# Will this change to a Trainium2 kernel pass its check?

The kernel runs 3 model parts in a row (qwen306, citri, f5) on the 8 cores of one Trainium2 chip. It is written with Tile and Bass and kept as a source tree under src/, which a build step joins into one file. The check builds it, runs it in the instruction-level simulator with the race detector on, and compares the outputs with a reference. The source before the change passes.

## The change

~~~diff
--- a/src/citri/config.py
+++ b/src/citri/config.py
@@ -7,6 +7,6 @@
 B_AT = (74, 72)
 POSITIONS = 640
 EPS = 1e-6
-WARM = {"halo": 7, "gelu": 8, "gate": (5, 6)}
+WARM = {"halo": 7, "gelu": 8, "pool": 8, "gate": (5, 6)}
 EDGE = 52
 
--- a/src/citri/gate.py
+++ b/src/citri/gate.py
@@ -1,55 +1,42 @@
 from concourse import mybir
 from src.citri.halo import blank_outside
-from src.common.mm import blocks, chain, cols
+from src.citri.mix import y_of
+from src.common.mm import chain, cols
 from src.common.order import Section
 from src.common.warm import warm
 from src.f5 import setup as f5
-from src.citri.config import COLS, CT, HT, POSITIONS, WARM
+from src.citri.config import COLS, CT, POSITIONS, WARM
 ALU, ACT, AX = mybir.AluOpType, mybir.ActivationFunctionType, mybir.AxisListType
-def down(k, s, b, half):
-    t, n = k.t, COLS[b]
+def biased(k, s, b, half):
+    n = COLS[b]
     for i in range(3 * half, 3 * half + 3):
-        w = [k.stream.use(s, f"cdown{b}{j}")[0].t for j in range(3)]
-        m = chain(s, cols(k.arena.bank(half), i % 3, n), [(cols(blocks(w[kk // 4], 4)[:, kk % 4, :], i), t["hid"][:, kk, 0:n]) for kk in range(HT)])
-    return s.pe(m)
-def biased(k, s, b, half, done):
-    n = COLS[b]
-    s.act.need(done)
-    for i in range(3 * half, 3 * half + 3):
-        y = cols(k.arena.bank(half), i % 3, n)
-        m = s.act(k.nc.scalar.activation(k.t["yb"][:, i, 0:n], y, ACT.Identity, bias=k.consts.col(f"b_down{b}", i)))
-    s.ends_at(m, k.arena.psum[0])
-    return blank_outside(k, s, m, 3 * half) if b == 0 else m
-def gate(k, b, fill, during=None, behind=None):
+        m = s.act(k.nc.scalar.activation(k.t["yb"][:, i, 0:n], y_of(k, b, i, n), ACT.Identity, bias=k.consts.col(f"b_down{b}", i)))
+    s.ends_at(m, k.arena.psum[0], k.arena.psum[1])
+    return m
+def gate(k, b, fill, during, behind=None):
     nc, t, c, ar = k.nc, k.t, k.consts, k.arena
     n = COLS[b]
     with Section(k, f"citri_gate{b}") as s:
+        y = [biased(k, s, b, half) for half in range(2)]
+        s.sp.need(y[0])
+        k.stream.pump(s, fill)
+        half = s.dve(nc.vector.tensor_scalar(out=t["lsh"][:, b, :], in0=c.span(f"ls{b}"), scalar1=0.5, scalar2=None, op0=ALU.mult))
         if b == 0:
-            f5.silu_cond(k, s)
-        y0 = down(k, s, b, 0)
-        if during:
-            during(s)
+            y = [blank_outside(k, s, y[i], 3 * i) for i in range(2)]
+        keep = during(s)
+        warm(k, s, WARM["pool"], 4)
         total = m = s.dve(nc.vector.tensor_reduce(out=t["pool"][:], in_=t["parts"][:].rearrange("p r f -> p f r"), axis=AX.X, op=ALU.add))
         s.dve.need(m)
         m = s.dve(nc.vector.scalar_tensor_tensor(out=t["pool16"][:], in0=t["pool"][:], scalar=1.0 / POSITIONS, in1=c.span(f"b_down{b}"), op0=ALU.mult, op1=ALU.add))
-        half = s.dve(nc.vector.tensor_scalar(out=t["lsh"][:, b, :], in0=c.span(f"ls{b}"), scalar1=0.5, scalar2=None, op0=ALU.mult))
         w, _ = k.stream.use(s, f"cse{b}")
         s.pe.need(m)
         z = ar.bank(7)[0:96, 0:1]
         s.dve.need(s.pe(chain(s, z, [(cols(w.t, i, 96), t["pool16"][:, i : i + 1]) for i in range(CT)])))
         m = s.dve(nc.vector.tensor_scalar(out=t["z16"][0:96, :], in0=z, scalar1=c.col(f"b_sq{b}")[0:96, :], scalar2=0.0, op0=ALU.add, op1=ALU.max))
-        y = [biased(k, s, b, 0, y0)]
-        y1 = down(k, s, b, 1)
         s.pe.need(m)
         for i in range(CT):
             m = nc.tensor.matmul(ar.bank(7)[:, 8 + i : 9 + i], w.t[0:96, 576 + 128 * i : 704 + 128 * i], t["z16"][0:96, :], start=True, stop=True)
         last = s.pe(m)
-        for j in range(3):
-            k.stream.free(s, f"cdown{b}{j}", y1)
-        s.ends_at(y1, t["hid"])
-        s.sp.need(total)
-        k.stream.pump(s, fill)
-        mod = f5.modulate(k, s, 5, None) if b == 0 else None
         warm(k, s, WARM["gate"][b], 4)
         s.dve.need(last)
         ex = m = s.dve(nc.vector.tensor_tensor(out=t["gate"][:], in0=ar.bank(7)[:, 8:14], in1=c.span(f"b_ex{b}"), op=ALU.add))
@@ -57,12 +44,9 @@
         m = s.act(nc.scalar.activation(t["gate"][:], t["gate"][:], ACT.Tanh, scale=0.5))
         s.dve.need(m, half)
         m = s.dve(nc.vector.scalar_tensor_tensor(out=t["gate"][:], in0=t["gate"][:], scalar=1.0, in1=t["lsh"][:, b, :], op0=ALU.add, op1=ALU.mult))
-        s.dve.need(m)
+        s.dve.need(m, *y)
         for fine in (False, True) if b == 0 else (False,):
             for i in range(CT):
-                if i == 3 and not fine:
-                    y.append(biased(k, s, b, 1, y1))
-                s.dve.need(y[i // 3])
                 x = t["xc0"][:, i, 2 : 2 + n] if b == 0 else t["x1"][:, i, 2 : 2 + n]
                 out = t["x1"][:, i, 0:n] if fine else t[f"xc1{i}"][:, 0:n] if b == 0 else t["y1T"][:, i, :]
                 x1 = s.dve(nc.vector.scalar_tensor_tensor(out=out, in0=t["yb"][:, i, 0:n], scalar=t["gate"][:, i : i + 1], in1=x, op0=ALU.mult, op1=ALU.add))
@@ -70,8 +54,8 @@
                     s.ends_at(x1, t[f"xc1{i}"])
                 if behind:
                     behind(s, i, x1)
-        if b == 0:
-            s.ends_at(f5.keep(k, s, 5, mod), ar.psum[2])
+        if keep:
+            keep()
         k.stream.free(s, f"cse{b}", last)
         s.ends_at(ex, ar.psum[3])
         s.ends_at(x1, *(t[x] for x in ("pool", "pool16", "lsh", "z16", "gate", "yb", "x1")), c.cols[1], c.cols[2])
--- a/src/citri/mix.py
+++ b/src/citri/mix.py
@@ -11,10 +11,13 @@
     for i in range(10 * part, 10 * part + 10):
         m = s.dve(k.nc.vector.tensor_scalar(out=k.t[f"dg{b}"][:, i, :], in0=k.consts.ident[:], scalar1=k.consts.col(f"taps{b}", i), scalar2=None, op0=ALU.mult))
     s.ends_at(m, k.t[f"dg{b}"], k.consts.cols[1], k.consts.ident)
-def mix(k, b, fill, x):
-    block(k, b, fill)
+def mix(k, b, x):
+    block(k, b)
     x.all_gather((k.t["parts"][:], k.t["part"][:], "R p f -> S p R f"))
-def block(k, b, fill):
+def y_of(k, b, i, n):
+    at = (COLS[b] + 1) * (i // 3)
+    return k.arena.bank(i % 3)[:, at : at + n]
+def block(k, b):
     nc, t, c, ar = k.nc, k.t, k.consts, k.arena
     n, dg = COLS[b], k.t[f"dg{b}"]
     xc = [t[f"xc1{i}"] for i in range(CT)] if b else [t["xc0"][:, i, :] for i in range(CT)]
@@ -26,8 +29,6 @@
             own = own_columns(k, s)
             warm(k, s, WARM["halo"], 4)
             s.pe.need(own)
-            s.sp.need(own)
-            k.stream.pump(s, fill)
         wide = lambda i: c.cols16[:, tap + i : tap + i + 1].to_broadcast([128, 128])
         m = chain(s, ar.bank(2)[:, 0:n], [(wide(j * CT + i), xc[i][:, j : j + n]) for i in range(CT) for j in range(TAPS)])
         s.act.need(s.pe(m))
@@ -74,12 +75,15 @@
         s.ends_at(spreaded, ar.psum[1])
         up.append(s.pe(project(2, range(1, 4))))
         warm(k, s, WARM["gelu"], 7)
-        gelu, sums = [], []
+        gelu, summed = [], []
+        own = [(at, t["sums"][:, e]) for e, at in enumerate((slice(A_AT[b], A_AT[b] + 64), slice(B_AT[b], B_AT[b] + 16)))]
         def total(g):
+            four = slice(4 * g, 4 * g + 4)
             s.dve.need(gelu[g])
-            for e, (at, w0) in enumerate(((A_AT[b], 64), (B_AT[b], 16))):
-                m = s.dve(nc.vector.tensor_reduce(out=t["sums"][:, e, 4 * g : 4 * g + 4], in_=t["hid"][:, 4 * g : 4 * g + 4, at : at + w0], axis=AX.X, op=ALU.add))
-            sums.append(m)
+            for at, sums in own:
+                m = s.dve(nc.vector.tensor_reduce(out=sums[:, four], in_=t["hid"][:, four, at], axis=AX.X, op=ALU.add))
+            s.dve.need(m)
+            summed.append(s.dve(nc.vector.tensor_tensor(out=t["hid"][:, four, n], in0=own[0][1][:, four], in1=own[1][1][:, four], op=ALU.add)))
         for g in range(3):
             if g:
                 biased.append(bias(g))
@@ -96,24 +100,32 @@
                 total(g - 1)
         s.ends_at(m, t["rstd"], t["bias"])
         total(2)
-        s.dve.need(*sums)
-        m = s.dve(nc.vector.tensor_tensor(out=t["sums16"][:], in0=t["sums"][:, 0, :], in1=t["sums"][:, 1, :], op=ALU.add))
         downs = [k.stream.use(s, f"cdown{b}{j}") for j in range(3)]
-        s.pe.need(m, *[x for _, x in downs])
-        for i in range(CT):
-            pairs = [(cols(blocks(downs[kk // 4][0].t, 4)[:, kk % 4, :], i), t["sums16"][:, kk : kk + 1]) for kk in range(HT)]
-            m = chain(s, ar.bank(7)[:, i : i + 1], pairs)
-        s.dve.need(s.pe(m))
-        pooled = s.dve(nc.vector.tensor_copy(t["part"][:], ar.bank(7)[:, 0:CT]))
+        def down(i, k0=0, k1=HT):
+            for kk in range(k0, k1, 4):
+                s.pe.need(summed[kk // 4], downs[kk // 4][1])
+            pairs = [(cols(blocks(downs[kk // 4][0].t, 4)[:, kk % 4, :], i), t["hid"][:, kk, 0 : n + 1]) for kk in range(k0, k1)]
+            return chain(s, y_of(k, b, i, n + 1), pairs, first=not k0, more=k1 < HT)
+        for k0 in range(0, HT, 4):
+            for i in range(3):
+                down(i, k0, k0 + 4)
+        for i in range(3, CT):
+            m = down(i)
+        done = s.pe(m)
+        s.dve.need(done)
+        for bank, banks in ((ar.psum[0], 2), (ar.psum[1], 1)):
+            got = bank[:, 0 : 512 * banks].rearrange("p (a n) -> p a n", n=512)[:, :, n :: n + 1][:, :, 0:2]
+            out = t["part"][:].rearrange("p (h a) -> p a h", h=2)[:, 0:2] if banks == 2 else t["part"][:].rearrange("p (h a) -> p a h", h=2)[:, 2:3]
+            pooled = s.dve(nc.vector.tensor_copy(out, got))
         for j in range(3):
             k.stream.free(s, f"cup{b}{j}", up[j])
-            s.ends_at(pooled, downs[j][0].t)
+            k.stream.free(s, f"cdown{b}{j}", done)
         s.ends_at(conv, *(xc if b else [t["xc0"]]), dg, c.cols16)
         s.ends_at(sq[1], t["cen"])
         s.ends_at(cen[1], t["mean"])
         s.ends_at(up[2], t["h"], t["sq"])
-        s.ends_at(pooled, t["part"], t["sums"], t["sums16"], ar.psum[3])
-        s.ends_at(pooled, t["hid"])
+        s.ends_at(done, t["hid"])
+        s.ends_at(pooled, t["part"], t["sums"], *ar.psum)
         s.ends_at(h[1], c.cols[1])
         s.ends_at(biased[2], c.cols[2])
 
--- a/src/citri/plan.py
+++ b/src/citri/plan.py
@@ -15,11 +15,10 @@
     "mean": (15680, [P, 92], F32),
     "rstd": (10048, [P, 92], F32),
     "h": (70080, [P, 6, 94], BF16),
-    "hid": (71264, [P, 12, 92], BF16),
+    "hid": (71264, [P, 12, 94], BF16),
     "yb": (16384, [P, 6, 92], F32),
     "x1": (18592, [P, 6, 92], F32),
     "sums": (20800, [P, 3, 12], F32),
-    "sums16": (20960, [P, 12], BF16),
     "part": (20992, [P, 6], F32),
     "parts": (21024, [P, 8, 6], F32),
     "pool": (21216, [P, 6], F32),
--- a/src/f5/setup.py
+++ b/src/f5/setup.py
@@ -35,7 +35,6 @@
     s.ends_at(m, f["th"], f["sc16"], k.consts.cols[2])
 def modulate(k, s, bank, ready):
     f = k.f
-    s.pe.need(ready)
     w = [k.stream.use(s, f"fmod{j}") for j in range(2)]
     s.pe.need(*[loaded for _, loaded in w])
     for i in range(6):
@@ -45,11 +44,14 @@
         k.stream.free(s, f"fmod{j}", last)
     s.ends_at(last, f["sc16"])
     return last
-def keep(k, s, bank, done):
-    s.dve.need(done)
-    m = s.dve(k.nc.vector.tensor_tensor(out=k.f["modS"][:], in0=k.arena.bank(bank)[:, 0:6], in1=k.consts.span("f5_b_mod"), op=ALU.add))
-    s.ends_at(m, k.f["modS"], k.consts.cols[2])
-    return m
+def condition(k, s):
+    silu_cond(k, s)
+    done = modulate(k, s, 5, None)
+    def keep():
+        s.dve.need(done)
+        m = s.dve(k.nc.vector.tensor_tensor(out=k.f["modS"][:], in0=k.arena.bank(5)[:, 0:6], in1=k.consts.span("f5_b_mod"), op=ALU.add))
+        s.ends_at(m, k.f["modS"], k.consts.cols[2], k.arena.psum[2])
+    return keep
 def derived(k, s):
     nc, f, c = k.nc, k.f, k.consts
     for j, (scale, gate, bias) in enumerate(((SCALE_A, GATE_A, "f5_b_o"), (SCALE_M, GATE_M, "f5_b_down"))):
--- a/src/qwen306/mlp.py
+++ b/src/qwen306/mlp.py
@@ -91,7 +91,7 @@
         last = down(k, s, q["hidP"], prod, groups, keep)
         s.ends_at(last, q["hidP"], *(k.stream.items[f"down{j}"].t for j in range(GROUPS)))
     x.to_partner(*((q[f"partR{i}"][:], q[f"partS{i}"][:]) for i in range(2)))
-def finish(k):
+def finish(k, fill):
     nc, q, ar = k.nc, k.q, k.arena
     groups = (6, 0, 4), (7, 4, 6), (3, 6, 8)
     with Section(k, "qwen_down") as s:
@@ -108,6 +108,8 @@
             y.append(s.dve(nc.vector.tensor_tensor(out=flat(q["y0T"][:, c0:c1, :]), in0=acc, in1=flat(q["x2T"][:, c0:c1, :]), op=ALU.add)))
             s.ends_at(y[-1], ar.psum[bank // 2])
         last = down(k, s, q["hidO"], [None] * GROUPS, groups, output)
+        s.sp.need(y[-1])
+        k.stream.pump(s, fill)
         for j in range(GROUPS):
             k.stream.free(s, f"down{j}", last)
         for kk in range(KT):
--- a/src/schedule.py
+++ b/src/schedule.py
@@ -48,20 +48,20 @@
     qmlp.own_pass(k)
     with exchange(k, q["partR0"][:], q["partR1"][:], k.t["eA"][:], sems=3) as x:
         qmlp.partner_pass(k, x)
-        qmlp.finish(k)
+        qmlp.finish(k, "fwo0")
         halo.gather(k, x, 2)
 def citri(k):
     t, f = k.t, k.f
     with exchange(k, t["parts"][:]) as x:
-        mix(k, 0, "fqkv", x)
-    gate(k, 0, "fup1")
+        mix(k, 0, x)
+    gate(k, 0, "fup2", lambda s: setup.condition(k, s))
     mod = (f["mod"][:].rearrange("p (r f) -> p r f", r=8), f["modS"][:], "R p f -> S p R f")
     entry = [(f[f"hA{i}"][:].rearrange("p r k t -> p r (k t)"), f[f"hS{i}"][:].rearrange("p k t -> p (k t)"), "R p f -> S p R f") for i in range(2)]
     entry.append((f["rsA"][:], f["rsS"][:], "R p f -> S p R f"))
     with exchange(k, t["parts"][:], *(out for out, _, _ in (mod, *entry)), sems=5) as x:
         x.all_gather(mod, sem=1)
-        mix(k, 1, None, x)
-        gate(k, 1, "fup3", lambda s: setup.prepare(k, s), lambda s, i, ready: setup.mean(k, s, i, ready))
+        mix(k, 1, x)
+        gate(k, 1, "fdown0", lambda s: setup.prepare(k, s), lambda s, i, ready: setup.mean(k, s, i, ready))
         f5_attention.centre(k)
         x.gather_each(*entry[:2], sem=2)
         f5_attention.norm(k)
~~~

## Review

The diff makes f5/setup.py's condition pass None to modulate and drops the s.pe.need(ready) there, while gate now runs it through during(s). What do silu_cond and modulate read and write, and which waits stand before the matmuls that take sc16?

~~~text
$ cat -n src/f5/setup.py | sed -n '1,75p'
1	from concourse import mybir
2	from src.common.mm import blocks, chain, cols, turn_blocks
3	from src.f5.config import GATE_A, GATE_M, KT, SCALE, SCALE_A, SCALE_M, SHIFT_A
4	ALU, ACT = mybir.AluOpType, mybir.ActivationFunctionType
5	def load(k, s):
6	    for j, n in enumerate(("f5_cos", "f5_sin")):
7	        m = s.dma(k.loads[2], k.f["cnat"][:, j], k.ins[n].rearrange("(i p) f -> p i f", p=128))
8	    s.ends_at(m, k.f["cnat"])
9	def tables(k, s):
10	    nc, f, ar = k.nc, k.f, k.arena
11	    a = s.pool(nc.gpsimd.memset(f["turn"][:], 0.0))
12	    b = s.pool(nc.gpsimd.memset(f["spread"][:], 0.0))
13	    s.pool.need(a, b)
14	    for odd, fill in ((1, 1.0), (0, -1.0)):
15	        half = f["turn"][:].rearrange("p (i e) -> p i e", e=2)[:, :, odd]
16	        turn = s.pool(nc.gpsimd.affine_select(out=half, in_=half, pattern=[[-2, 64]], compare_op=ALU.not_equal, fill=fill, base=odd - 1, channel_multiplier=1))
17	    wide = f["spread"][:].rearrange("p (h i e) -> p h i e", h=2, e=2)
18	    spread = s.pool(nc.gpsimd.affine_select(out=wide, in_=wide, pattern=[[0, 2], [-1, 32], [0, 2]], compare_op=ALU.not_equal, fill=1.0, base=0, channel_multiplier=1))
19	    s.dve.need(s.pe(turn_blocks(s, ar.bank16(7), [f["cnat"][:, j, i, :] for j in range(2) for i in range(4)])))
20	    m = s.dve(nc.vector.tensor_copy(f["c32"][:].rearrange("p j n -> p (j n)"), ar.bank16(7)[0:32, :]))
21	    for j, n in enumerate(("cosT", "sinT")):
22	        yield
23	        s.pe.need(m, spread)
24	        s.dve.need(s.pe(nc.tensor.matmul(ar.bank(7), f["spread"][:], f["c32"][:, j, :], start=True, stop=True)))
25	        m = s.dve(nc.vector.tensor_copy(f[n][:], ar.bank(7)))
26	    s.ends_at(turn, f["turn"])
27	    s.ends_at(m, f["spread"], f["cnat"], f["c32"], f["cosT"], f["sinT"], ar.psum[3])
28	def silu_cond(k, s):
29	    nc, f, cond = k.nc, k.f, k.consts.span("f5_cond")
30	    m = s.act(nc.scalar.activation(f["th"][:], cond, ACT.Tanh, scale=0.5))
31	    s.dve.need(m)
32	    m = s.dve(nc.vector.scalar_tensor_tensor(out=f["th"][:], in0=f["th"][:], scalar=1.0, in1=cond, op0=ALU.add, op1=ALU.mult))
33	    s.dve.need(m)
34	    m = s.dve(nc.vector.tensor_scalar(out=f["sc16"][:], in0=f["th"][:], scalar1=0.5, scalar2=None, op0=ALU.mult))
35	    s.ends_at(m, f["th"], f["sc16"], k.consts.cols[2])
36	def modulate(k, s, bank, ready):
37	    f = k.f
38	    s.pe.need(ready)
39	    w = [k.stream.use(s, f"fmod{j}") for j in range(2)]
40	    s.pe.need(*[loaded for _, loaded in w])
41	    for i in range(6):
42	        m = chain(s, k.arena.bank(bank)[:, i : i + 1], [(cols(blocks(w[kk // 4][0].t, 4)[:, kk % 4, :], i), f["sc16"][:, kk : kk + 1]) for kk in range(KT)])
43	    last = s.pe(m)
44	    for j in range(2):
45	        k.stream.free(s, f"fmod{j}", last)
46	    s.ends_at(last, f["sc16"])
47	    return last
48	def keep(k, s, bank, done):
49	    s.dve.need(done)
50	    m = s.dve(k.nc.vector.tensor_tensor(out=k.f["modS"][:], in0=k.arena.bank(bank)[:, 0:6], in1=k.consts.span("f5_b_mod"), op=ALU.add))
51	    s.ends_at(m, k.f["modS"], k.consts.cols[2])
52	    return m
53	def derived(k, s):
54	    nc, f, c = k.nc, k.f, k.consts
55	    for j, (scale, gate, bias) in enumerate(((SCALE_A, GATE_A, "f5_b_o"), (SCALE_M, GATE_M, "f5_b_down"))):
56	        nc.vector.tensor_scalar(out=f["mod1"][:, 8 * j : 8 * j + 8], in0=f["mod"][:, 8 * scale : 8 * scale + 8], scalar1=1.0, scalar2=None, op0=ALU.add)
57	        m = s.dve(nc.vector.tensor_tensor(out=f["mb"][:, 8 * j : 8 * j + 8], in0=f["mod"][:, 8 * gate : 8 * gate + 8], in1=c.span(bias), op=ALU.mult))
58	    s.ends_at(m, f["mod"], f["mod1"], f["mb"], c.cols[2])
59	    return m
60	def prepare(k, s):
61	    nc, f, c = k.nc, k.f, k.consts
62	    item, loaded = k.stream.use(s, "fqkv")
63	    w, acc = blocks(item.t, KT), k.arena.bank(3)
64	    sh = s.dve(nc.vector.tensor_copy(f["sh16"][:], f["mod"][:, 8 * SHIFT_A : 8 * SHIFT_A + 8]))
65	    s.pe.need(loaded, sh)
66	    for j in range(3):
67	        m = chain(s, acc[:, j : j + 1], [(cols(w[:, kk, :], j), f["sh16"][:, kk : kk + 1]) for kk in range(KT)])
68	    shifted = s.pe(m)
69	    s.dve.need(derived(k, s), shifted)
70	    for j, (n, scale) in enumerate((("q", 1.0), ("k", SCALE), ("v", 1.0))):
71	        m = s.dve(nc.vector.tensor_scalar(out=f["bias"][:, j : j + 1], in0=acc[:, j : j + 1], scalar1=c.col(f"f5_b_{n}"), scalar2=scale, op0=ALU.add, op1=ALU.mult))
72	    s.ends_at(m, f["bias"], k.arena.psum[1], c.cols[2])
73	    s.ends_at(shifted, f["sh16"], item.t)
74	def scale_weights(k, s):
75	    nc, f, m = k.nc, k.f, None
~~~

silu_cond writes sc16 on s.dve at line 34; modulate reads it on PE at line 42, and the call s.pe.need(ready) at line 38 goes away, leaving line 40. Hazard one is that read. From gate.py's Section import: what do need and ends_at emit, and does Section order tile accesses by itself?

~~~text
$ cat -n src/common/order.py | sed -n '1,80p'
1	from typing import NamedTuple
2	class Mark(NamedTuple):
3	    lane: object
4	    n: int
5	class Lane:
6	    def __init__(self, engine, sem):
7	        self.engine, self.sem, self.n, self.seen = engine, sem, 0, {}
8	    def __call__(self, inst):
9	        inst.then_inc(self.sem, 1)
10	        self.n += 1
11	        return Mark(self, self.n)
12	    def need(self, *marks):
13	        for m in marks:
14	            if m is not None and self.seen.get(m.lane, 0) < m.n:
15	                self.engine.wait_ge(m.lane.sem, m.n)
16	                self.seen[m.lane] = m.n
17	class Section:
18	    def __init__(self, kit, name):
19	        self.kit, self.name, nc = kit, name, kit.nc
20	        self.pe = Lane(nc.tensor, kit.sems["pe"])
21	        self.act = Lane(nc.scalar, kit.sems["act"])
22	        self.dve = Lane(nc.vector, kit.sems["dve"])
23	        self.pool = Lane(nc.gpsimd, kit.sems["pool"])
24	        self.sp = Lane(nc.sync, kit.sems["sp"])
25	        self.dmas, self.ends, self.done = {}, {}, {}
26	    def __enter__(self):
27	        self.guard = self.kit.tc.tile_critical(name=self.name, done=self.done)
28	        self.guard.__enter__()
29	        return self
30	    def dma(self, sem, out, in_, engine=None):
31	        lane = self.dmas.setdefault(id(sem), Lane(None, sem))
32	        (engine or self.kit.nc.sync).dma_start(out=out, in_=in_).then_inc(sem, 16)
33	        lane.n += 16
34	        return Mark(lane, lane.n)
35	    def ends_at(self, mark, *tensors):
36	        for t in tensors:
37	            self.ends[id(t)] = (t, mark)
38	    def __exit__(self, *exc):
39	        if exc[0] is None:
40	            for t, mark in self.ends.values():
41	                self.done.setdefault((mark.lane.sem, mark.n), []).append(t[:])
42	            for lane in (self.pe, self.act, self.dve, self.pool, self.sp, *self.dmas.values()):
43	                if lane.n:
44	                    self.done.setdefault((lane.sem, lane.n), [])
45	        return self.guard.__exit__(*exc)
~~~

order.py shows that need emits a wait_ge for each mark that is neither None nor already covered by an earlier wait of that lane, and Section adds no waits of its own between accesses within a section. modulate line 40 waits for the marks from stream.use of fmod. Where are stream.use, pump and free defined?

~~~text
$ grep -rnE 'class Stream|def (use|pump|free|warm|chain|blank_outside)\b|fmod|fwo|fdown|fup|"fqkv"|stream\.pump|sc16|"th"|"modS"' src
src/citri/mix.py:30:            k.stream.pump(s, fill)
src/citri/gate.py:51:        k.stream.pump(s, fill)
src/citri/halo.py:35:def blank_outside(k, s, ready, i):
src/schedule.py:56:        mix(k, 0, "fqkv", x)
src/schedule.py:57:    gate(k, 0, "fup1")
src/schedule.py:58:    mod = (f["mod"][:].rearrange("p (r f) -> p r f", r=8), f["modS"][:], "R p f -> S p R f")
src/schedule.py:64:        gate(k, 1, "fup3", lambda s: setup.prepare(k, s), lambda s, i, ready: setup.mean(k, s, i, ready))
src/qwen306/start.py:11:        k.stream.pump(s, "wq")
src/qwen306/start.py:12:        k.stream.pump(s, "wv", nc.scalar)
src/qwen306/mlp.py:65:            k.stream.pump(s, "cdown10")
src/qwen306/mlp.py:82:        k.stream.pump(s, "cse1")
src/common/mm.py:1:def chain(s, acc, pairs, ready=None, first=True, more=False):
src/common/warm.py:1:def warm(k, s, n, bank):
src/common/stream.py:8:class Stream:
src/common/stream.py:28:    def pump(self, s, last, engine=None):
src/common/stream.py:42:    def use(self, s, name):
src/common/stream.py:46:    def free(self, s, name, mark):
src/f5/mlp.py:13:        wo = [k.stream.use(s, f"fwo{j}") for j in range(2)]
src/f5/mlp.py:30:            k.stream.free(s, f"fwo{j}", last)
src/f5/mlp.py:40:                item, loaded = k.stream.use(s, f"fup{2 * g + i // 4}")
src/f5/mlp.py:48:        downs = [k.stream.use(s, f"fdown{j}") for j in range(4)]
src/f5/mlp.py:71:            k.stream.free(s, f"fup{j}", up)
src/f5/mlp.py:72:            k.stream.free(s, f"fdown{j}", last)
src/f5/setup.py:30:    m = s.act(nc.scalar.activation(f["th"][:], cond, ACT.Tanh, scale=0.5))
src/f5/setup.py:32:    m = s.dve(nc.vector.scalar_tensor_tensor(out=f["th"][:], in0=f["th"][:], scalar=1.0, in1=cond, op0=ALU.add, op1=ALU.mult))
src/f5/setup.py:34:    m = s.dve(nc.vector.tensor_scalar(out=f["sc16"][:], in0=f["th"][:], scalar1=0.5, scalar2=None, op0=ALU.mult))
src/f5/setup.py:35:    s.ends_at(m, f["th"], f["sc16"], k.consts.cols[2])
src/f5/setup.py:39:    w = [k.stream.use(s, f"fmod{j}") for j in range(2)]
src/f5/setup.py:42:        m = chain(s, k.arena.bank(bank)[:, i : i + 1], [(cols(blocks(w[kk // 4][0].t, 4)[:, kk % 4, :], i), f["sc16"][:, kk : kk + 1]) for kk in range(KT)])
src/f5/setup.py:45:        k.stream.free(s, f"fmod{j}", last)
src/f5/setup.py:46:    s.ends_at(last, f["sc16"])
src/f5/setup.py:50:    m = s.dve(k.nc.vector.tensor_tensor(out=k.f["modS"][:], in0=k.arena.bank(bank)[:, 0:6], in1=k.consts.span("f5_b_mod"), op=ALU.add))
src/f5/setup.py:51:    s.ends_at(m, k.f["modS"], k.consts.cols[2])
src/f5/setup.py:62:    item, loaded = k.stream.use(s, "fqkv")
src/f5/setup.py:76:    item = k.stream.use(s, "fqkv")[0]
src/f5/plan.py:12:    "th": (58880, [P, 8], F32),
src/f5/plan.py:13:    "sc16": (58912, [P, 8], BF16),
src/f5/plan.py:14:    "modS": (58944, [P, 6], F32),
src/f5/plan.py:54:    out = [(f"fmod{j}", 3072, [(cut(4), rows(ins["f5_w_mod"][512 * j : 512 * (j + 1), :]))]) for j in range(2)]
src/f5/plan.py:55:    out.append(("fqkv", 3072, [(cut(8, 128 * j, 128 * (j + 1)), rows(ins[f"f5_w_{n}"])) for j, n in enumerate("qkv")]))
(46 lines in all)
~~~

The grep places pump, use and free in common/stream.py, and the src lines printed name sc16 in setup.py and f5/plan.py. Which mark does use return as loaded, and what do pump and free wait on?

~~~text
$ cat -n src/common/stream.py | sed -n '1,60p'
1	from src.common.arena import BF16, P, RING
2	from src.common.order import Section
3	SEMS = 12
4	class Item:
5	    def __init__(self, name, cols, parts):
6	        self.name, self.cols, self.parts = name, cols, parts
7	        self.at = self.t = self.sem = self.mark = self.section = self.freed = None
8	class Stream:
9	    def __init__(self, kit):
10	        self.kit = kit
11	        self.sems = [kit.tc.alloc_semaphore(f"ring{i}") for i in range(SEMS)]
12	        self.items, self.order, self.issued, self.head = {}, [], 0, 0
13	    def plan(self, loads, elsewhere={}):
14	        for name, cols, parts in loads:
15	            self.items[name] = item = Item(name, cols, parts)
16	            item.at, item.sem = elsewhere.get(name), self.sems[len(self.order) % SEMS]
17	            if item.at is None:
18	                item.at = self.head if self.head + 2 * cols <= RING else 0
19	                self.head = item.at + (2 * cols + 31) // 32 * 32
20	            item.t = self.kit.arena.at(f"w_{name}", [P, cols], BF16, item.at)
21	            self.order.append(item)
22	    def overwritten(self, item):
23	        end = item.at + 2 * item.cols
24	        return [o for o in self.order[: self.order.index(item)] if o.at < end and item.at < o.at + 2 * o.cols]
25	    def fill(self, last):
26	        with Section(self.kit, f"stream_{last}") as s:
27	            self.pump(s, last)
28	    def pump(self, s, last, engine=None):
29	        while self.issued < len(self.order):
30	            item = self.order[self.issued]
31	            self.issued += 1
32	            for before in self.overwritten(item):
33	                assert before.freed, f"{item.name} would overwrite {before.name}, still in use"
34	                if before.freed[0] is s:
35	                    s.sp.need(before.freed[1])
36	            for view, src in item.parts:
37	                item.mark = s.dma(item.sem, view(item.t), src, engine)
38	            item.section = s
39	            s.ends_at(item.mark, item.t)
40	            if item.name == last:
41	                return item
42	    def use(self, s, name):
43	        item = self.items[name]
44	        assert item.section is not None, f"{name} is not loaded yet"
45	        return item, (item.mark if item.section is s else None)
46	    def free(self, s, name, mark):
47	        self.items[name].freed = (s, mark)
48	        s.ends_at(mark, self.items[name].t)
~~~

stream.py lines 42-45: use returns no mark for an item loaded in another section, and line 33 refuses a pump over an unfreed item. Open hazards: sc16 read on PE, ring overwrite by fup2 and fdown0, banks 0 to 2, hid growing to 94 columns, the section's end marks. Which waits does the PE lane have in src, and could blank_outside, warm or chain add one?

~~~text
$ grep -rnE 'pe\.need|def (warm|blank_outside)|ready|tensor\.wait_ge' src
src/citri/mix.py:28:            s.pe.need(own)
src/citri/mix.py:54:            s.pe.need(items[g][1])
src/citri/mix.py:102:        s.pe.need(m, *[x for _, x in downs])
src/citri/gate.py:37:        s.pe.need(m)
src/citri/gate.py:43:        s.pe.need(m)
src/citri/halo.py:35:def blank_outside(k, s, ready, i):
src/citri/halo.py:37:    s.dve.need(ready)
src/schedule.py:64:        gate(k, 1, "fup3", lambda s: setup.prepare(k, s), lambda s, i, ready: setup.mean(k, s, i, ready))
src/qwen306/mlp.py:13:def gate_up(k, s, h, hid, ready, second, extra=iter(()), late=None):
src/qwen306/mlp.py:22:            s.pe.need(loaded, *([read[j - 2], prod[j - 2]] if j > 1 else []))
src/qwen306/mlp.py:25:                m = chain(s, cols(bank, i), [(cols(blocks(item.t, KT)[:, kk, :], i), h[:, kk, :]) for kk in range(KT)], ready)
src/qwen306/mlp.py:51:def down(k, s, hid, ready, groups, each):
src/qwen306/mlp.py:56:            m = chain(s, cols(k.arena.bank(bank), m8 - c0), pairs, [ready[kk // 4] for kk in range(HT)])
src/qwen306/mlp.py:114:            s.pe.need(y[(kk > 3) + (kk > 5)])
src/qwen306/qkv.py:37:        s.pe.need(self.ev_t.get(i - 2))
src/qwen306/qkv.py:86:        s.pe.need(self.ev_t[i], self.ev_q.get(i - 3))
src/qwen306/qkv.py:88:            s.pe.need(self.scaled[name])
src/qwen306/qkv.py:125:        s.pe.need(self.roped[i], self.ev_r.get(i - 1))
src/qwen306/oproj.py:47:    s.pe.need(xo)
src/common/mm.py:1:def chain(s, acc, pairs, ready=None, first=True, more=False):
src/common/mm.py:3:        if ready:
src/common/mm.py:4:            s.pe.need(ready[i])
src/common/norm.py:4:def mean_over_width(k, s, acc, tiles, ready):
src/common/norm.py:6:        s.pe.need(ready[i * len(ready) // len(tiles)] if ready else None)
src/common/norm.py:9:def rstd_diagonal(k, s, squares, ready, n, back, eps, bank, rs, diag, idle=0, spare=None):
src/common/norm.py:13:        s.pe.need(ready[i])
src/common/norm.py:28:def spread(k, s, diag, n, bank, ready):
src/common/norm.py:30:    s.pe.need(ready)
src/common/norm.py:34:def spread_rstd(k, s, squares, ready, n, back, eps, bank, rs, diag, idle=0, spare=None):
src/common/norm.py:35:    _, m = rstd_diagonal(k, s, squares, ready, n, back, eps, bank, rs, diag, idle, spare)
src/common/warm.py:1:def warm(k, s, n, bank):
src/common/consts.py:45:    def turn_rows(self, s, page, bank, ready):
src/common/consts.py:47:        s.pe.need(*ready)
src/common/attend.py:17:        self.acc[u], ready = self.room(u)
src/common/attend.py:18:        self.s.pe.need(*ready)
src/common/attend.py:27:        s.pe.need(self.norm.get(t))
src/common/attend.py:30:            s.pe.need(*(self.back[o][b // 4] for o in (t - 1, t - 2) if o in self.back and len(self.back[o]) > b // 4))
src/common/attend.py:49:        s.pe.need(self.out.get(t - 1))
src/common/attend.py:51:            s.pe.need(self.back[t][kt // 4] if t in self.back else None)
src/common/softmax.py:12:def normalize(k, s, st, u, blocks, ready):
(65 lines in all)
~~~

The diff's new gate calls blank_outside before during(s), imported from halo.py, and the earlier grep put its definition at halo.py line 35. Which lanes does blank_outside use, and does it make PE wait for any DVE mark ahead of the matmuls in modulate?

~~~text
$ cat -n src/citri/halo.py | sed -n '1,60p'
1	from concourse import bass
2	from src.common import kit
3	from src.citri.config import EDGE
4	def blank_edges(k, s):
5	    for record, ab in ((0, 0), (9, 1)):
6	        m = s.dve(k.nc.vector.memset(k.t["eA"][:, record, ab, :], 0.0))
7	    s.ends_at(m, k.t["eA"])
8	    s.ends_at(s.dve(k.nc.vector.memset(k.t["eS"][:], 1.0)), k.t["eS"])
9	    s.ends_at(s.dve(k.nc.vector.memset(k.t["sq"][:], 0.0)), k.t["sq"])
10	def edges(k, s, acc, x, c0, c1):
11	    for ab, (lo, hi) in enumerate(((0, 64), (64, 80))):
12	        ends = lambda v: v[:, :, lo:hi].rearrange("p k (f t) -> p k f t", t=4)[:, :, :: (hi - lo) // 4 - 1, :]
13	        out = k.t["eS"][:, ab, 0:48].rearrange("p (f k t) -> p k f t", f=2, k=6)[:, c0:c1]
14	        m = s.dve(k.nc.vector.tensor_tensor(out=out, in0=ends(acc), in1=ends(x[:, c0:c1, :]), op=k.alu.add))
15	    s.ends_at(m, k.t["eS"])
16	def gather(k, x, sem):
17	    record = lambda ap: ap.rearrange("p r a x -> p r (a x)")
18	    x.all_gather((record(k.t["eA"][:, 1:9]), k.t["eS"][:].rearrange("p a x -> p (a x)"), "R p f -> S p R f"), sem=sem)
19	def own_columns(k, s):
20	    nc, q, t = k.nc, k.q, k.t
21	    xc, e = t["xc0"], t["eA"]
22	    nc.vector.tensor_copy(xc[:, :, 4:68], q["y0T"][:, 0:6, 0:64])
23	    nc.vector.tensor_copy(xc[:, :, 76:92], q["y0T"][:, 0:6, 64:80])
24	    nc.vector.tensor_copy(e[:, 0, 1, 24:48], e[:, 8, 0, 24:48])
25	    m = s.dve(nc.vector.tensor_copy(e[:, 9, 0, 0:24], e[:, 1, 1, 0:24]))
26	    s.dve.need(m)
27	    flat, groups = e[:].rearrange("p r a x -> p (r a x)"), xc[:].rearrange("p k (g t) -> p k g t", t=4)
28	    apart = 4 * EDGE - 24
29	    for ab, (first, last) in enumerate(((0, 17), (18, 23))):
30	        src = flat[:, bass.ds(k.rank(kit.DVE) * (2 * EDGE) + (EDGE * ab + 24), 2 * apart)]
31	        src = src.rearrange("p (w x) -> p w x", w=2)[:, :, 0:24].rearrange("p w (k t) -> p k w t", k=6)
32	        m = s.dve(nc.vector.tensor_copy(groups[:, :, first : last + 1 : last - first, :], src))
33	    s.ends_at(m, xc, q["y0T"], t["eA"])
34	    return m
35	def blank_outside(k, s, ready, i):
36	    nc, t = k.nc, k.t
37	    s.dve.need(ready)
38	    for c0, record, ab in ((0, 0, 0), (90, 2, 1)):
39	        y = t["yb"][:, i : i + 3, c0 : c0 + 2]
40	        flag = t["eA"][:, bass.ds(k.rank(kit.DVE) + record, 1), ab, 48:49].to_broadcast([128, 3, 2])
41	        m = s.dve(nc.vector.tensor_tensor(out=y, in0=y, in1=flag, op=k.alu.mult))
42	    s.ends_at(m, t["eA"])
43	    return m
~~~

halo.py lines 35-43 use the DVE lane alone, and gate.py's printed pe.need calls at lines 37 and 43 stand after during(s), so no PE wait for line 34's DVE mark has appeared. Starting from hid in the diff's citri/plan.py hunk and sc16 in f5/plan.py: who else lies at 58912 and 71264 to 73520?

~~~text
$ grep -rnE '^ +"\w+": \((5[6-9]|7[0-9])[0-9]{3},|^ +"(xc0|eA|eS|lsh|gate|z16|pool16)": \(|RING =|BASE =|^ +"(dg|xc1)|f"(dg|xc1)\{.*\}": ' src
src/citri/plan.py:4:    "dg0": (53760, [P, 30, 128], BF16),
src/citri/plan.py:5:    "dg1": (61440, [P, 30, 128], BF16),
src/citri/plan.py:6:    "xc0": (4096, [P, 6, 96], BF16),
src/citri/plan.py:7:    **{f"xc1{i}": (5248 + 192 * i, [P, 96], BF16) for i in range(6)},
src/citri/plan.py:8:    "eS": (6400, [P, 2, EDGE], BF16),
src/citri/plan.py:9:    "eA": (49152, [P, 12, 2, EDGE], BF16),
src/citri/plan.py:17:    "h": (70080, [P, 6, 94], BF16),
src/citri/plan.py:18:    "hid": (71264, [P, 12, 92], BF16),
src/citri/plan.py:26:    "pool16": (21248, [P, 6], BF16),
src/citri/plan.py:27:    "z16": (21280, [P, 1], BF16),
src/citri/plan.py:28:    "gate": (21312, [P, 6], F32),
src/citri/plan.py:29:    "lsh": (21344, [P, 2, 6], F32),
src/citri/plan.py:34:IN_RING = {"y1all": (54528, [P, 8, 768], BF16)}
src/qwen306/plan.py:43:IN_RING = {"y0all": (33024, [P, 8, 1024], BF16)}
src/common/arena.py:4:RING = 126 * 1024
src/f5/plan.py:9:    "cnat": (74240, [P, 2, 4, 32], BF16),
src/f5/plan.py:12:    "th": (58880, [P, 8], F32),
src/f5/plan.py:13:    "sc16": (58912, [P, 8], BF16),
src/f5/plan.py:14:    "modS": (58944, [P, 6], F32),
src/f5/plan.py:15:    "mod": (58976, [P, 48], F32),
src/f5/plan.py:16:    "mod1": (59168, [P, 16], F32),
src/f5/plan.py:17:    "mb": (59232, [P, 16], F32),
src/f5/plan.py:18:    "bias": (59296, [P, 3], F32),
src/f5/plan.py:19:    "rs": (59328, [P, 1], F32),
src/f5/plan.py:20:    "sh16": (59360, [P, 8], BF16),
src/f5/plan.py:21:    "wt": (59392, [P, 384], F32),
src/f5/plan.py:32:    "t1": (59392, [P, 2, 512], BF16),
src/f5/plan.py:36:    "dg": (70912, [P, 64], F32),
src/f5/plan.py:46:    "x16": (71168, [P, 8, 64], BF16),
~~~

citri/plan.py line 4 puts dg0 at 53760 with 30 x 128 BF16 = 7680 bytes, to 61440; f5/plan.py line 13 puts sc16 at 58912, inside it. An early PE read would thus find dg0's bytes. How do the docs name such a read: a race, or a stale or unwritten read?

~~~text
$ grep -rnE '[Rr]ace detect|uninit|unwritten|stale|another tensor|tile_critical|not written' docs
(library or docs, not printed)
~~~

docs 02-tile.md line 118 says a critical section gets no waits from Tile between its instructions, so the missing PE wait on sc16 is not filled in; 02-psum.md line 206 is on accesses of two engines, with no order between them, to the same PSUM bank and quadrant. From the simulator's check: which error names does lib hold for an unordered pair, and which for a read of unwritten or foreign bytes?

~~~text
$ grep -rnE 'class \w*(Race|Uninit|Unwritten|Stale|Conflict|Hazard)\w*|[Rr]ace(Error|Condition)|[Uu]ninitiali[sz]ed|detect_race|race_detect\w* *=' lib/concourse
(library or docs, not printed)
~~~

That search gave race_detector.pyi lines 41-54 and 112-141 for races and check_uninitialized_reads in timeline_sim.py line 176 for unwritten reads. sc16's bytes held dg0, so the kind turns on ownership. In bass_interp.py, does a read of bytes last written through another tensor raise?

~~~text
$ grep -rnE 'uninit|owner|another tensor|written by|rd\.(read|write|access|check)|race_detector\.\w+\(|last_writ|other tensor|reused' lib/concourse/bass_interp.py
(library or docs, not printed)
~~~

Those bass_interp.py lines did not show whether ownership of bytes is checked. Across lib, where is an unwritten read defined, and does allocating a tensor over dg0's old bytes make sc16 unwritten again for a PE read ahead of the DVE write?

~~~text
$ grep -rnE 'nitialized_read|mark_(un)?init|poison|(SBUF|PSUM|sbuf|psum|memory)[^.]{0,60}(uninitiali[sz]ed|unwritten)|(uninitiali[sz]ed|unwritten)[^.]{0,60}(SBUF|PSUM|sbuf|psum|memory)|(tensor|tile) that (no longer|was)|no longer (own|hold)|before it is written' lib/concourse
(library or docs, not printed)
~~~

The search pointed to bass_interp_rust.pyi: lines 453 and 465 name the flag check_uninitialized_reads and line 919 a method mark_initialized_by_host that takes a memref, but these matches did not say what a new tensor over old bytes does. In that stub, is initialisation kept per tensor or per address?

~~~text
$ grep -rnE 'nitiali[sz]|owner|stale|overlap|memref|another|unwritten|[Rr]ace' lib/concourse/bass_interp_rust.pyi
(library or docs, not printed)
~~~

The stub answered: bass_interp_rust.pyi lines 461-463 say that, with check_uninitialized_reads on (its default), a read raises if its bytes are unwritten or come from another tensor. sc16 lies at 58912 in dg0's range, and PE has no wait for the DVE write. The ring contents, mix's bank reuse and hid's neighbours stay open. Does the check stop at the sc16 read?

## Verdict

1. The change moves silu_cond and modulate into condition, run by during(s) early in citri_gate0, and deletes the s.pe.need(ready) of setup.py line 38. Ready was already None there.
2. Before, modulate came after s.pe.need(m) at gate.py lines 37 and 43. Those DVE marks are later than the one of silu_cond line 34, so PE had waited for sc16.
3. Now both needs follow during(s). The need on loaded (line 40) waits only if fmod was pumped in the same section (stream.py line 45). The new fill through fwo0 sits in qwen_down, so it is likely None. blank_outside uses DVE (halo.py lines 37-43). Lane.need is the wait (order.py lines 12-16), and Tile adds none between the instructions of a critical section.
4. ACT first runs six bias activations, then tanh; DVE writes sc16 after that. PE likely starts modulate at section entry, well before.
5. sc16 lies at 58912 (f5/plan.py line 13), inside dg0, 53760 to 61440 (citri/plan.py line 4). PE would find dg0's bytes under sc16. With check_uninitialized_reads on, its default, the simulator raises on another tensor's bytes (bass_interp_rust.pyi lines 461-463), likely before the later DVE write could show as a race.
6. Open, weighed lower: ring overwrites by fup2 and fdown0, waits before down reuses banks 0 to 2, and hid's end, 71264 + 12 x 94 x 2 = 73520, against neighbours not all listed.

Forecast: bad read.

## The check

~~~text
tile_stack_qwen306_citri_f5.py: 34 modules, 1745 lines
E   concourse.bass_interp.WorkerFailure: Worker process crashed during simulation: 1 (exit code 1), 2 (exit code 1), 3 (exit code 1), 4 (exit code 1), 5 (exit code 1), 6 (exit code 1), 7 (exit code 1), 8 (exit code 1)
E   Worker 1 raised RuntimeError: Attempt to read data for sbuf tensor timed_kernel/f_sc16_200 (id: 111) accessed memory that's potentially conflicting with
E     - timed_kernel/c_dg0_162 (debug: Some(OpDebugInfo(OpDebugInfoData { op_name: None, tensorizer_id: None, filename: Some("tile_stack_qwen306_citri_f5.py"), lineno: Some(24), bass_funcname: Some("common_arena__Arena.at"), kernel_name: Some("test_tile_stack_qwen306_citri_f5:timed_kernel"), 
E    [len(self.mem_ids) = 197]
E   caused by RuntimeError: in instruction I-4511: OpDebugInfo(OpDebugInfoData { op_name: None, tensorizer_id: None, filename: Some("tile_stack_qwen306_citri_f5.py"), lineno: Some(278), bass_funcname: Some("common_mm__chain"), kernel_name: Some("test_tile_stack_qwen306_citri_f5:timed_kernel"), 
E   (The other workers' errors are in this exception's `raised`, and on stderr.)
1 failed
~~~

## Finding the cause

The run showed that the check stops at chain's read of f_sc16 over bytes of c_dg0 in instruction I-4511. What does the changed setup.py hold between silu_cond and condition, and which line can hand the DVE mark of the sc16 write to PE?

~~~text
$ cat -n src/f5/setup.py | sed -n '28,56p'
28	def silu_cond(k, s):
29	    nc, f, cond = k.nc, k.f, k.consts.span("f5_cond")
30	    m = s.act(nc.scalar.activation(f["th"][:], cond, ACT.Tanh, scale=0.5))
31	    s.dve.need(m)
32	    m = s.dve(nc.vector.scalar_tensor_tensor(out=f["th"][:], in0=f["th"][:], scalar=1.0, in1=cond, op0=ALU.add, op1=ALU.mult))
33	    s.dve.need(m)
34	    m = s.dve(nc.vector.tensor_scalar(out=f["sc16"][:], in0=f["th"][:], scalar1=0.5, scalar2=None, op0=ALU.mult))
35	    s.ends_at(m, f["th"], f["sc16"], k.consts.cols[2])
36	def modulate(k, s, bank, ready):
37	    f = k.f
38	    w = [k.stream.use(s, f"fmod{j}") for j in range(2)]
39	    s.pe.need(*[loaded for _, loaded in w])
40	    for i in range(6):
41	        m = chain(s, k.arena.bank(bank)[:, i : i + 1], [(cols(blocks(w[kk // 4][0].t, 4)[:, kk % 4, :], i), f["sc16"][:, kk : kk + 1]) for kk in range(KT)])
42	    last = s.pe(m)
43	    for j in range(2):
44	        k.stream.free(s, f"fmod{j}", last)
45	    s.ends_at(last, f["sc16"])
46	    return last
47	def condition(k, s):
48	    silu_cond(k, s)
49	    done = modulate(k, s, 5, None)
50	    def keep():
51	        s.dve.need(done)
52	        m = s.dve(k.nc.vector.tensor_tensor(out=k.f["modS"][:], in0=k.arena.bank(5)[:, 0:6], in1=k.consts.span("f5_b_mod"), op=ALU.add))
53	        s.ends_at(m, k.f["modS"], k.consts.cols[2], k.arena.psum[2])
54	    return keep
55	def derived(k, s):
56	    nc, f, c = k.nc, k.f, k.consts
~~~

The crash text names the chain in modulate, reached from gate through during(s). In the changed gate.py, which PE, ACT and DVE waits stand ahead of during(s), and would a wait of PE for the sc16 mark form a circle with any of them?

~~~text
$ cat -n src/citri/gate.py | sed -n '10,61p'
10	def biased(k, s, b, half):
11	    n = COLS[b]
12	    for i in range(3 * half, 3 * half + 3):
13	        m = s.act(k.nc.scalar.activation(k.t["yb"][:, i, 0:n], y_of(k, b, i, n), ACT.Identity, bias=k.consts.col(f"b_down{b}", i)))
14	    s.ends_at(m, k.arena.psum[0], k.arena.psum[1])
15	    return m
16	def gate(k, b, fill, during, behind=None):
17	    nc, t, c, ar = k.nc, k.t, k.consts, k.arena
18	    n = COLS[b]
19	    with Section(k, f"citri_gate{b}") as s:
20	        y = [biased(k, s, b, half) for half in range(2)]
21	        s.sp.need(y[0])
22	        k.stream.pump(s, fill)
23	        half = s.dve(nc.vector.tensor_scalar(out=t["lsh"][:, b, :], in0=c.span(f"ls{b}"), scalar1=0.5, scalar2=None, op0=ALU.mult))
24	        if b == 0:
25	            y = [blank_outside(k, s, y[i], 3 * i) for i in range(2)]
26	        keep = during(s)
27	        warm(k, s, WARM["pool"], 4)
28	        total = m = s.dve(nc.vector.tensor_reduce(out=t["pool"][:], in_=t["parts"][:].rearrange("p r f -> p f r"), axis=AX.X, op=ALU.add))
29	        s.dve.need(m)
30	        m = s.dve(nc.vector.scalar_tensor_tensor(out=t["pool16"][:], in0=t["pool"][:], scalar=1.0 / POSITIONS, in1=c.span(f"b_down{b}"), op0=ALU.mult, op1=ALU.add))
31	        w, _ = k.stream.use(s, f"cse{b}")
32	        s.pe.need(m)
33	        z = ar.bank(7)[0:96, 0:1]
34	        s.dve.need(s.pe(chain(s, z, [(cols(w.t, i, 96), t["pool16"][:, i : i + 1]) for i in range(CT)])))
35	        m = s.dve(nc.vector.tensor_scalar(out=t["z16"][0:96, :], in0=z, scalar1=c.col(f"b_sq{b}")[0:96, :], scalar2=0.0, op0=ALU.add, op1=ALU.max))
36	        s.pe.need(m)
37	        for i in range(CT):
38	            m = nc.tensor.matmul(ar.bank(7)[:, 8 + i : 9 + i], w.t[0:96, 576 + 128 * i : 704 + 128 * i], t["z16"][0:96, :], start=True, stop=True)
39	        last = s.pe(m)
40	        warm(k, s, WARM["gate"][b], 4)
41	        s.dve.need(last)
42	        ex = m = s.dve(nc.vector.tensor_tensor(out=t["gate"][:], in0=ar.bank(7)[:, 8:14], in1=c.span(f"b_ex{b}"), op=ALU.add))
43	        s.act.need(m)
44	        m = s.act(nc.scalar.activation(t["gate"][:], t["gate"][:], ACT.Tanh, scale=0.5))
45	        s.dve.need(m, half)
46	        m = s.dve(nc.vector.scalar_tensor_tensor(out=t["gate"][:], in0=t["gate"][:], scalar=1.0, in1=t["lsh"][:, b, :], op0=ALU.add, op1=ALU.mult))
47	        s.dve.need(m, *y)
48	        for fine in (False, True) if b == 0 else (False,):
49	            for i in range(CT):
50	                x = t["xc0"][:, i, 2 : 2 + n] if b == 0 else t["x1"][:, i, 2 : 2 + n]
51	                out = t["x1"][:, i, 0:n] if fine else t[f"xc1{i}"][:, 0:n] if b == 0 else t["y1T"][:, i, :]
52	                x1 = s.dve(nc.vector.scalar_tensor_tensor(out=out, in0=t["yb"][:, i, 0:n], scalar=t["gate"][:, i : i + 1], in1=x, op0=ALU.mult, op1=ALU.add))
53	                if b == 0 and not fine:
54	                    s.ends_at(x1, t[f"xc1{i}"])
55	                if behind:
56	                    behind(s, i, x1)
57	        if keep:
58	            keep()
59	        k.stream.free(s, f"cse{b}", last)
60	        s.ends_at(ex, ar.psum[3])
61	        s.ends_at(x1, *(t[x] for x in ("pool", "pool16", "lsh", "z16", "gate", "yb", "x1")), c.cols[1], c.cols[2])
~~~

setup.py lines 28-35 showed that silu_cond returns nothing, line 49 that modulate gets None, and line 39 waits only for the weights. gate.py lines 20-26 hold no PE wait, and ACT and DVE there wait for nothing from modulate, so no circle forms. Does a wait for the sc16 mark let the kernel pass?

The message names a read of f_sc16 by a chain matmul over bytes of c_dg0. In citri_gate0 the new condition runs silu_cond and then modulate at gate.py line 26, ahead of the PE waits at lines 32 and 36. setup.py line 34 writes sc16 on DVE, after the tanh that ACT issues behind six bias activations. PE waits at line 39 only for weights, whose marks are likely None because they were loaded in an earlier section, so it reads 58912 while dg0's bytes (53760 to 61440) are still there. The old gate called modulate after s.pe.need on later DVE marks. The change set this off by moving modulate ahead of those waits; the old gate passed None as well, so the deleted s.pe.need(ready) had emitted no wait.

~~~diff
--- a/src/f5/setup.py
+++ b/src/f5/setup.py
@@ -33,10 +33,11 @@
     s.dve.need(m)
     m = s.dve(nc.vector.tensor_scalar(out=f["sc16"][:], in0=f["th"][:], scalar1=0.5, scalar2=None, op0=ALU.mult))
     s.ends_at(m, f["th"], f["sc16"], k.consts.cols[2])
+    return m
 def modulate(k, s, bank, ready):
     f = k.f
     w = [k.stream.use(s, f"fmod{j}") for j in range(2)]
-    s.pe.need(*[loaded for _, loaded in w])
+    s.pe.need(ready, *[loaded for _, loaded in w])
     for i in range(6):
         m = chain(s, k.arena.bank(bank)[:, i : i + 1], [(cols(blocks(w[kk // 4][0].t, 4)[:, kk % 4, :], i), f["sc16"][:, kk : kk + 1]) for kk in range(KT)])
     last = s.pe(m)
@@ -45,8 +46,7 @@
     s.ends_at(last, f["sc16"])
     return last
 def condition(k, s):
-    silu_cond(k, s)
-    done = modulate(k, s, 5, None)
+    done = modulate(k, s, 5, silu_cond(k, s))
     def keep():
         s.dve.need(done)
         m = s.dve(k.nc.vector.tensor_tensor(out=k.f["modS"][:], in0=k.arena.bank(5)[:, 0:6], in1=k.consts.span("f5_b_mod"), op=ALU.add))
~~~

The read of sc16 over dg0's bytes should go away, because PE waits for the DVE write before modulate. The kernel likely passes; what stays open is mix's reuse of banks 0 to 2 and the ring, which these lines did not settle.

~~~text
tile_stack_qwen306_citri_f5.py: 34 modules, 1745 lines
Relative error of output 0 in the simulator: 3.079e-03
Relative error of output 1 in the simulator: 3.588e-03
Relative error of output 2 in the simulator: 4.451e-03
1 passed
~~~

The fix was run again with one part left out at a time (lines of the changed kernel):
- src/f5/setup.py:36: needed; without it: E   concourse.bass_interp.WorkerFailure: Worker process crashed during simulation: 1 (exit code 1), 2 (exit code 1), 3 (exit code 1), 4 (exit code 1), 5 (exit code 1), 6 (exit code 1), 7 (exit code 1)
- src/f5/setup.py:39: needed; without it: E   concourse.bass_interp.WorkerFailure: Worker process crashed during simulation: 1 (exit code 1), 2 (exit code 1), 3 (exit code 1), 4 (exit code 1), 5 (exit code 1), 6 (exit code 1), 7 (exit code 1)
- src/f5/setup.py:48: needed; without it: E   concourse.bass_interp.WorkerFailure: Worker process crashed during simulation: 1 (exit code 1), 2 (exit code 1), 3 (exit code 1), 4 (exit code 1), 5 (exit code 1), 6 (exit code 1), 7 (exit code 1)

## Why

In citri_gate0 the change calls silu_cond and then modulate through during(s), ahead of both s.pe.need(m) calls of gate.py; the old order had these before modulate. DVE writes sc16 at setup.py line 34, and modulate's chain reads it on PE with no wait for that write. sc16 starts at 58912, inside dg0 (53760 to 61440), and the failing run reported a read of f_sc16 potentially conflicting with c_dg0. Once silu_cond returned its mark, condition passed it on and PE waited for it, the run passed; with any one of these three parts left out the workers crashed, though those lines are cut before the cause. In both versions that passed, PE waited before modulate's matmuls for the DVE mark of the sc16 write or a later one; in the change as first checked it did not.

Read before the verdict: src/f5/setup.py:1-75, src/common/order.py:1-80, src/common/stream.py:1-60, src/citri/halo.py:1-60.
